# Will this change to a Trainium2 kernel pass its check?

The kernel runs 3 model parts in a row (unet, mamba780, pythia1b) on the 8 cores of one Trainium2 chip. It is written with Tile and Bass and kept as a source tree under src/, which a build step joins into one file. The check builds it, runs it in the instruction-level simulator with the race detector on, and compares the outputs with a reference. The source before the change passes.

## The change

~~~diff
--- a/src/common/arena.py
+++ b/src/common/arena.py
@@ -1,7 +1,7 @@
 from contextlib import contextmanager
 from src.common.kernel import BF, F32, P
 BASE, END = 16512, 229344
-SIZES = dict(CONST=8192, UW=33280, UG=23040, UA=19968, MO=9216, PK=49152, MA=27648, MW=28928, YT=7680, SPARE=5600)
+SIZES = dict(CONST=8192, UW=33280, UG=23040, UA=19968, MO=9216, PK=49152, MA=27648, MW=29568, YT=7680, SPARE=4960)
 START, _at = {}, BASE
 for _name, _size in SIZES.items():
     START[_name] = _at
--- /dev/null
+++ b/src/common/warm.py
@@ -0,0 +1,4 @@
+def warm(k, n, bank):
+    for _ in range(n):
+        k.pe.matmul(bank[:], k.sb["eye_bf"][:], k.sb["warm"][:])
+
--- a/src/mamba/config.py
+++ b/src/mamba/config.py
@@ -6,7 +6,7 @@
 CHUNKS = 10
 EXTRA = 4
 FOLD = ((0, 10, 128), (1, 11, 96), (8, 12, 16), (9, 13, 16))
-Z, U, BC, DT, WIDTH = 0, 384, 768, 1024, 1030
+Z, U, BC, DT, DT_END, WIDTH = 0, 384, 768, 1024, 1030, 1056
 EPS = 1e-5
 MASK = -(2.0**100)
 EIGHT = ("core_a", "core_b", "hbm")
--- a/src/mamba/prep.py
+++ b/src/mamba/prep.py
@@ -2,7 +2,7 @@
 from src.common.consts import repeat_table, second_table
 from src.common.kernel import ALU, BF
 from src.common.stream import RING, TURN, ring
-from src.mamba.config import FOLD, MASK
+from src.mamba.config import DT_END, FOLD, MASK
 from src.mamba.plan import L_BC, L_BCX, L_DT, L_DTX, L_U, L_UX, L_Z, L_ZX, vectors
 NVEC = 13
 def columns_begin(k):
@@ -56,11 +56,12 @@
     for i in (L_Z, L_ZX, L_U, L_UX, L_BC, L_BCX, L_DT, L_DTX):
         v.wait_ge(ring(k, i), TURN * (i // RING + 1))
     for ch in range(10):
-        v.tensor_scalar(s["win"][:, ch], s["win"][:, ch], s["gcol"][:, ch : ch + 1], None, ALU.mult).then_inc(k.sem("mp.w"), 1)
+        w = s["win"][:, ch, 0:DT_END]
+        v.tensor_scalar(w, w, s["gcol"][:, ch : ch + 1], None, ALU.mult).then_inc(k.sem("mp.w"), 1)
 def repeats(k):
     s, v = k.sb, k.dve
     v.wait_ge(k.sem("mp.w"), 10)
     for ch, x, rows in FOLD:
-        w = s["win"][0:rows, ch]
-        v.scalar_tensor_tensor(w, s["win"][0:rows, x], s["gcol"][0:rows, x : x + 1], w, ALU.mult, ALU.add).then_inc(k.sem("mp.w"), 1)
+        w = s["win"][0:rows, ch, 0:DT_END]
+        v.scalar_tensor_tensor(w, s["win"][0:rows, x, 0:DT_END], s["gcol"][0:rows, x : x + 1], w, ALU.mult, ALU.add).then_inc(k.sem("mp.w"), 1)
 
--- a/src/mamba/proj.py
+++ b/src/mamba/proj.py
@@ -1,5 +1,5 @@
 from src.common.exchange import arrival
-from src.mamba.config import CHUNKS, DT, MINE, WIDTH, Z
+from src.mamba.config import CHUNKS, DT, DT_END, MINE, Z
 from src.mamba.norm import GATHER
 def begin(k):
     for piece, value in (("A", 48), ("F", 96), ("B", 48)):
@@ -10,7 +10,7 @@
     s, pe = k.sb, k.pe
     for i in range(3):
         for ch in range(CHUNKS):
-            mm = pe.matmul(bank[:, 6 * i : 6 * i + 6], s["yT"][:, ch, 128 * i : 128 * i + 128], s["win"][:, ch, DT:WIDTH], start=(ch == 0), stop=(ch == 9))
+            mm = pe.matmul(bank[:, 6 * i : 6 * i + 6], s["yT"][:, ch, 128 * i : 128 * i + 128], s["win"][:, ch, DT:DT_END], start=(ch == 0), stop=(ch == 9))
     mm.then_inc(k.sem("mj.pe"), 1)
 def channels(k, bank, first):
     for ch in range(CHUNKS):
--- a/src/pythia/plan.py
+++ b/src/pythia/plan.py
@@ -8,7 +8,7 @@
 PLAN += pack("MA", 0, [("kp", (P, TOK, HEAD), BF)])
 PLAN += pack("UW", 0, [("wup", (P, CHUNKS, 128 * UP), BF)])
 PLAN += [("wdown", (P, UP, 2048), BF, "MW", 0), ("pwo", (P, 2, 2048), BF, "MW", 32768)]
-PLAN += pack("SPARE", 4352, [("prow", (NROWS, 128), BF), ("pcol", (P, NROWS), F32), ("rot", (64, 64), BF)])
+PLAN += pack("SPARE", 3712, [("prow", (NROWS, 128), BF), ("pcol", (P, NROWS), F32), ("rot", (64, 64), BF)])
 PLAN += pack("UA", 2560, [("xrow", (TOK, 128 * OWN), BF)])
 PLAN += pack("UA", 6400, [
     ("xh", (TOK, 128 * OWN), BF), ("xT", (P, CHUNKS, TOK), BF), ("ha", (P, CHUNKS, TOK), BF), ("hm", (P, CHUNKS, TOK), BF), ("pgain", (P, 4, CHUNKS, TOK), BF),
--- a/src/schedule.py
+++ b/src/schedule.py
@@ -1,6 +1,7 @@
 from src.common import arena, stream
 from src.common.exchange import PIECES, arrival, on_rank0_wait, sends_done
 from src.common.kernel import BF
+from src.common.warm import warm
 from src.common.tables import EXP, GELU, SILU, load_table
 from src.mamba import conv as m_conv, decay, gate, norm, output as m_output, plan as mamba, prep, proj, ssd
 from src.pythia import attention as p_attention, ffn, norm as p_norm, output as p_output, plan as pythia, prep as p_prep, qkv as p_qkv
@@ -17,24 +18,25 @@
     load.vectors(k)
     k.act.wait_ge(arrival(k, 0, "B"), 16)
     prep.dmas(k)
+    warm(k, 12, k.ps[7])
     conv.convolve1(k)
     after_gather(k, 0)
-    stream.issue(k, unet.L_C2, weights[unet.L_C2 : unet.EARLY])
-    stream.issue(k, pythia.L_KP, pythia.early(k))
+    stream.issue(k, unet.L_C2, weights[unet.L_C2 : unet.L_KS])
     conv.block2(k)
     prep.columns(k, k.ps[7])
     prep.diagonals(k)
     after_gather(k, 1)
-    stream.issue(k, unet.L_KS, weights[unet.EARLY :])
-    inputs = mamba.loads(k)
-    stream.issue(k, mamba.L_Z, inputs[0:2])
+    stream.issue(k, unet.L_KS, weights[unet.L_KS :])
+    stream.issue(k, pythia.L_KP, pythia.early(k))
+    warm(k, 12, k.ps[0])
     conv.convolve2(k)
     conv.block3(k)
     p_prep.dmas(k)
     after_gather(k, 2)
-    stream.issue(k, mamba.L_U, inputs[2:])
+    stream.issue(k, mamba.L_Z, mamba.loads(k))
     stream.issue(k, mamba.L_O, mamba.output_loads(k))
     stream.issue(k, pythia.L_K, pythia.resident(k, "k"))
+    warm(k, 14, k.ps[7])
     attention.run(k)
     conv.send(k, 3, "gB", 256)
     prep.gains(k)
@@ -42,66 +44,61 @@
     k.pe.wait_ge(k.sem("un.h"), 8)
     p_prep.columns(k, k.ps[5])
     p_prep.keys(k, (k.ps[0], k.ps[1]))
-    after_gather(k, 3)
-    stream.issue(k, pythia.L_Q, pythia.resident(k, "q"))
     output.project(k)
+    warm(k, 16, k.ps[7])
 def mamba_layer(k, y0):
     b = k.ps
     after_gather(k, 4)
-    stream.issue(k, pythia.L_V, pythia.resident(k, "vp"))
+    stream.issue(k, pythia.L_Q, pythia.resident(k, "qvp"))
     stream.issue(k, pythia.L_UP0, pythia.up(k, 0))
     stream.issue(k, pythia.L_UP1, pythia.up(k, 1))
     k.pe.wait_ge(k.sem("pk.ac"), 6)
     output.turn_rows(k)
     norm.squares(k)
     proj.begin(k)
-    got = output.send_rows(k, y0)
     proj.dt(k, b[0])
+    norm.sums(k, b[7])
     proj.channels(k, b[3], 384)
-    norm.sums(k, b[7])
-    for x in range(2):
-        proj.channels(k, b[1 + x], 768 + 128 * x)
+    proj.channels(k, b[1], 768)
+    decay.steps(k, b[0])
+    decay.cumulate(k, b[0])
+    decay.fades(k, 0, b[7])
+    proj.channels(k, b[2], 896)
+    decay.fades(k, 1, b[0])
     norm.spread(k, b[6])
-    decay.steps(k, b[0])
     m_conv.pad(k)
-    m_conv.scale(k, 2)
-    decay.cumulate(k, b[0])
-    for x in range(2):
+    for x in (2, 0, 1):
         m_conv.scale(k, x)
-    for m in (1, 2):
-        proj.channels(k, b[3 + m], 384 + 128 * m)
-    decay.fades(k, 0, b[7])
+    proj.channels(k, b[4], 512)
+    decay.fades(k, 2, b[7])
+    proj.channels(k, b[5], 640)
+    decay.fades(k, 3, b[0])
+    for x in (3, 4):
+        m_conv.scale(k, x)
+    m_conv.taps(k, 0)
+    decay.fades(k, 4, b[7])
+    m_conv.taps(k, 1)
     proj.gate(k, b[6], 2, "mn.dv", 2)
     gate.copy_z(k, 2, b[6])
-    for x in (3, 4):
-        m_conv.scale(k, x)
-    decay.fades(k, 1, b[0])
-    m_conv.taps(k, 0)
-    m_conv.taps(k, 1)
-    proj.gate(k, b[6], 1, "mg.z", 1)
-    decay.fades(k, 2, b[7])
-    gate.copy_z(k, 1, b[6])
-    m_conv.taps(k, 2)
-    decay.fades(k, 3, b[0])
-    proj.gate(k, b[6], 0, "mg.z", 2)
-    gate.copy_z(k, 0, b[6])
-    decay.fades(k, 4, b[7])
-    m_conv.taps(k, 3)
-    m_conv.taps(k, 4)
+    got = output.send_rows(k, y0)
+    for x in (2, 3, 4):
+        m_conv.taps(k, x)
     load_table(k, SILU)
     for x in range(5):
         m_conv.activate(k, x)
+    ssd.link(k, b[7])
+    proj.gate(k, b[6], 1, "mg.z", 1)
+    gate.copy_z(k, 1, b[6])
+    ssd.turn(k)
+    ssd.values(k)
     k.pe.wait_ge(k.sem("mf.ac"), 16)
     m_output.residual24(k, b[0])
-    k.pe.wait_ge(k.sem("mg.z"), 3)
-    m_output.residual(k, b[6])
+    proj.gate(k, b[6], 0, "mg.z", 2)
+    gate.copy_z(k, 0, b[6])
+    m_output.residual(k, b[3])
     k.sp.wait_ge(k.sem("mo.xp"), 1)
     k.sp.wait_ge(k.sem("mj.pe"), 9)
-    weights = pythia.last(k)
-    stream.issue(k, pythia.L_PO, weights[0:2])
-    ssd.link(k, b[7])
-    ssd.turn(k)
-    ssd.values(k)
+    stream.issue(k, pythia.L_PO, pythia.last(k)[0:2])
     gate.silu(k, 2)
     ssd.states(k, b[7], b[0])
     for c in (1, 0):
--- a/src/unet/load.py
+++ b/src/unet/load.py
@@ -34,6 +34,7 @@
     v.memset(s["ones_bf"][:], 1.0)
     v.memset(s["inv64"][:], 1.0 / 64)
     v.memset(s["neghalf"][:], -0.5)
+    v.memset(s["warm"][:], 0.0)
     v.memset(s["vec"][:, ZERO, :], 0.0)
     for g in ("gA", "gB"):
         v.memset(s[g][:, :, COL - 1 : COL], 0.0)
--- a/src/unet/plan.py
+++ b/src/unet/plan.py
@@ -48,12 +48,13 @@
     ("rec0", (P, 512), F32, "UA", 14944),
     ("rec1", (P, 128), F32, "UA", 16992),
     ("inv64", (P, 128), BF, "CONST", 3072),
+    ("warm", (P, 512), BF, "MA", 26496),
     ("neghalf", (P, 128), F32, "CONST", 3456),
     ("pt", (P, 2, 4, 512), BF, "UG", 0),
     ("ptc", (P, 4, 512), BF, "MA", 12288),
     ("yT", (P, CHUNKS, 384), BF, "YT", 0),
 ]
-L_C1, L_C2, L_Q, L_QS, L_K, EARLY, L_KS, L_V, L_VS, L_O = 0, 3, 6, 7, 8, 9, 10, 11, 12, 13
+L_C1, L_C2, L_Q, L_QS, L_K, L_KS, L_V, L_VS, L_O, EARLY = 0, 3, 6, 7, 8, 9, 10, 11, 12, 13
 LOADS = 14
 def _rows(dst, src):
     by = src.rearrange("(r q) n -> r q n", q=160)
~~~

## Review

The diff moves stream issues, resizes MW and SPARE, widens win to 1056 columns, adds warm matmuls and reorders mamba_layer. Most moved lines lie in src/schedule.py. What order of instructions and stream issues does the old schedule set in lines 1 to 80?

~~~text
$ cat -n src/schedule.py | sed -n '1,80p'
1	from src.common import arena, stream
2	from src.common.exchange import PIECES, arrival, on_rank0_wait, sends_done
3	from src.common.kernel import BF
4	from src.common.tables import EXP, GELU, SILU, load_table
5	from src.mamba import conv as m_conv, decay, gate, norm, output as m_output, plan as mamba, prep, proj, ssd
6	from src.pythia import attention as p_attention, ffn, norm as p_norm, output as p_output, plan as pythia, prep as p_prep, qkv as p_qkv
7	from src.unet import attention, conv, load, output, plan as unet
8	def after_gather(k, n):
9	    k.sp.wait_ge(arrival(k, n, "B"), 16 * (n // 2 + 1))
10	def unet_layer(k):
11	    load.dmas(k)
12	    weights = unet.loads(k)
13	    stream.issue(k, 0, weights[0 : unet.L_C2])
14	    load.turn(k)
15	    prep.columns_begin(k)
16	    conv.block1(k)
17	    load.vectors(k)
18	    k.act.wait_ge(arrival(k, 0, "B"), 16)
19	    prep.dmas(k)
20	    conv.convolve1(k)
21	    after_gather(k, 0)
22	    stream.issue(k, unet.L_C2, weights[unet.L_C2 : unet.EARLY])
23	    stream.issue(k, pythia.L_KP, pythia.early(k))
24	    conv.block2(k)
25	    prep.columns(k, k.ps[7])
26	    prep.diagonals(k)
27	    after_gather(k, 1)
28	    stream.issue(k, unet.L_KS, weights[unet.EARLY :])
29	    inputs = mamba.loads(k)
30	    stream.issue(k, mamba.L_Z, inputs[0:2])
31	    conv.convolve2(k)
32	    conv.block3(k)
33	    p_prep.dmas(k)
34	    after_gather(k, 2)
35	    stream.issue(k, mamba.L_U, inputs[2:])
36	    stream.issue(k, mamba.L_O, mamba.output_loads(k))
37	    stream.issue(k, pythia.L_K, pythia.resident(k, "k"))
38	    attention.run(k)
39	    conv.send(k, 3, "gB", 256)
40	    prep.gains(k)
41	    prep.repeats(k)
42	    k.pe.wait_ge(k.sem("un.h"), 8)
43	    p_prep.columns(k, k.ps[5])
44	    p_prep.keys(k, (k.ps[0], k.ps[1]))
45	    after_gather(k, 3)
46	    stream.issue(k, pythia.L_Q, pythia.resident(k, "q"))
47	    output.project(k)
48	def mamba_layer(k, y0):
49	    b = k.ps
50	    after_gather(k, 4)
51	    stream.issue(k, pythia.L_V, pythia.resident(k, "vp"))
52	    stream.issue(k, pythia.L_UP0, pythia.up(k, 0))
53	    stream.issue(k, pythia.L_UP1, pythia.up(k, 1))
54	    k.pe.wait_ge(k.sem("pk.ac"), 6)
55	    output.turn_rows(k)
56	    norm.squares(k)
57	    proj.begin(k)
58	    got = output.send_rows(k, y0)
59	    proj.dt(k, b[0])
60	    proj.channels(k, b[3], 384)
61	    norm.sums(k, b[7])
62	    for x in range(2):
63	        proj.channels(k, b[1 + x], 768 + 128 * x)
64	    norm.spread(k, b[6])
65	    decay.steps(k, b[0])
66	    m_conv.pad(k)
67	    m_conv.scale(k, 2)
68	    decay.cumulate(k, b[0])
69	    for x in range(2):
70	        m_conv.scale(k, x)
71	    for m in (1, 2):
72	        proj.channels(k, b[3 + m], 384 + 128 * m)
73	    decay.fades(k, 0, b[7])
74	    proj.gate(k, b[6], 2, "mn.dv", 2)
75	    gate.copy_z(k, 2, b[6])
76	    for x in (3, 4):
77	        m_conv.scale(k, x)
78	    decay.fades(k, 1, b[0])
79	    m_conv.taps(k, 0)
80	    m_conv.taps(k, 1)
~~~

What stands after line 80, in the rest of the mamba layer and in the pythia layer up to line 160?

~~~text
$ cat -n src/schedule.py | sed -n '81,160p'
81	    proj.gate(k, b[6], 1, "mg.z", 1)
82	    decay.fades(k, 2, b[7])
83	    gate.copy_z(k, 1, b[6])
84	    m_conv.taps(k, 2)
85	    decay.fades(k, 3, b[0])
86	    proj.gate(k, b[6], 0, "mg.z", 2)
87	    gate.copy_z(k, 0, b[6])
88	    decay.fades(k, 4, b[7])
89	    m_conv.taps(k, 3)
90	    m_conv.taps(k, 4)
91	    load_table(k, SILU)
92	    for x in range(5):
93	        m_conv.activate(k, x)
94	    k.pe.wait_ge(k.sem("mf.ac"), 16)
95	    m_output.residual24(k, b[0])
96	    k.pe.wait_ge(k.sem("mg.z"), 3)
97	    m_output.residual(k, b[6])
98	    k.sp.wait_ge(k.sem("mo.xp"), 1)
99	    k.sp.wait_ge(k.sem("mj.pe"), 9)
100	    weights = pythia.last(k)
101	    stream.issue(k, pythia.L_PO, weights[0:2])
102	    ssd.link(k, b[7])
103	    ssd.turn(k)
104	    ssd.values(k)
105	    gate.silu(k, 2)
106	    ssd.states(k, b[7], b[0])
107	    for c in (1, 0):
108	        gate.silu(k, c)
109	    ssd.inside(k, 2, b[4])
110	    ssd.carried(k, 2, b[7])
111	    gate.gate(k, 2, b[4])
112	    ssd.inside(k, 1, b[5])
113	    ssd.carried_pe(k, 1, b[0])
114	    ssd.inside(k, 0, b[3])
115	    gate.turn(k, 2, b[6])
116	    ssd.carried_dve(k, 1, b[0])
117	    on_rank0_wait(k, "un.rows", got)
118	    gate.send24(k)
119	    for c, bank, out in ((1, b[5], b[1]), (0, b[3], b[2])):
120	        gate.gate(k, c, bank)
121	        gate.turn(k, c, out)
122	    k.pe.wait_ge(k.sem("mg.out"), 1)
123	    m_output.last24(k, b[4])
124	    p_prep.gains(k)
125	    k.sp.wait_ge(k.sem("un.own"), 16)
126	    m_output.hand_over(k)
127	def pythia_layer(k, y1):
128	    b = k.ps
129	    load_table(k, EXP)
130	    k.pool.wait_ge(k.sem("mo.r"), 32)
131	    gate.send(k)
132	    k.sp.wait_ge(k.sem("mg.r"), 32)
133	    stream.issue(k, pythia.L_DN1, pythia.last(k)[2:])
134	    p_output.begin(k)
135	    p_norm.statistics(k)
136	    p_norm.turn(k, "xh", b[3], "pn.dv", 7)
137	    p_norm.affine(k, 0, "ha", b[3])
138	    p_norm.affine(k, 1, "hm", b[3])
139	    for i, bank in enumerate((b[1], b[2], b[6])):
140	        p_qkv.project(k, i, bank)
141	    p_qkv.finish(k, (b[1], b[2], b[6]), b[0])
142	    p_attention.scores(k, b[4], b[5])
143	    p_attention.softmax(k, b[5])
144	    ffn.up(k, b[7], range(0, 4))
145	    p_attention.turn(k, b[0], b[3])
146	    p_attention.mix(k, b[1])
147	    ffn.up(k, b[7], range(4, 8))
148	    load_table(k, GELU)
149	    ffn.gelu(k, b[7])
150	    p_norm.turn(k, "xrow", b[4], "mo.r", 32)
151	    p_norm.residual(k, b[4])
152	    m_output.project(k, 2, b[5])
153	    p_output.partial(k, b[6])
154	    for c in (2, 1, 0):
155	        m_output.block_scale(k, c)
156	    p_output.send(k, b[6])
157	    p_output.reduce_dve(k)
158	    m_output.project(k, 1, b[2])
159	    p_output.rows(k, b[0])
160	    m_output.project(k, 0, b[3])
~~~

Lines 1 to 160 gave the order: the old file sends rows right after proj.begin, and waits mg.z at 3 before residual. The hazards are the warm matmuls on banks 0 and 7, and the dropped mg.z wait with the moved bank users. For the second, the dropped mg.z wait and the later copies of z matter. What do copy_z, silu, gate, turn and send24 in src/mamba/gate.py wait for and increment?

~~~text
$ cat -n src/mamba/gate.py | sed -n '1,52p'
1	from src.common.kernel import ACT, ALU, BF
2	from src.mamba.config import MINE
3	def copy_z(k, c, bank):
4	    k.act.wait_ge(k.sem("mj.pe"), 9 - c)
5	    k.act.wait_ge(k.sem("mn.pool"), 1)
6	    k.act.activation(k.sb["sz"][:, c], bank[:, 0:MINE], ACT.Identity, scale=k.sb["rst"][:, c : c + 1]).then_inc(k.sem("mg.z"), 1)
7	def silu(k, c):
8	    k.act.wait_ge(k.sem("mg.z"), 3 - c)
9	    k.act.activation(k.sb["sz"][:, c], k.sb["sz"][:, c], ACT.Silu).then_inc(k.sem("mg.ac"), 1)
10	def gate(k, c, bank):
11	    s, v, a = k.sb, k.dve, k.act
12	    v.wait_ge(k.sem("ms.pe"), 10 - 2 * c)
13	    v.wait_ge(k.sem("mg.ac"), 3 - c)
14	    y = bank[:, 0:MINE]
15	    if c:
16	        v.wait_ge(k.sem("ms.dv"), 14 - c)
17	        v.tensor_tensor(s["ysum"][:, c - 1], y, s["ysum"][:, c - 1], ALU.add).then_inc(k.sem("mg.dv"), 1)
18	        v.wait_ge(k.sem("mg.dv"), 3 - c)
19	        y = s["ysum"][:, c - 1]
20	    v.tensor_tensor(s["mg"][:, c], y, s["sz"][:, c], ALU.mult).then_inc(k.sem("mg.out"), 1)
21	    a.wait_ge(k.sem("mg.out"), 3 - c)
22	    if c < 2:
23	        a.wait_ge(k.sem("mg.sq"), 2 - c)
24	    a.activation(s["sqj"][:], s["mg"][:, c], ACT.Square, accum_out=s["ssq"][:, c : c + 1]).then_inc(k.sem("mg.sq"), 1)
25	def turn(k, c, bank):
26	    s, pe, v, n = k.sb, k.pe, k.dve, 3 - c
27	    b = bank[:].bitcast(BF)
28	    pe.wait_ge(k.sem("mg.out"), n)
29	    for m in range(3):
30	        mm = pe.transpose(b[:, 128 * m : 128 * m + 128], s["mg"][:, c, 128 * m : 128 * m + 128], s["eye_bf"][:])
31	    mm.then_inc(k.sem("mg.pe"), 1)
32	    v.wait_ge(k.sem("mg.pe"), n)
33	    src = b[:, 0:384].rearrange("p (m t) -> p m t", m=3)
34	    gain = s["gcol"][:, 14:17].unsqueeze(2)
35	    if c == 2:
36	        v.tensor_tensor(s["gT24"][:], src[:, :, 104:128], gain.to_broadcast([128, 3, 24]), ALU.mult).then_inc(k.sem("mg.t"), 1)
37	    v.tensor_tensor(s["gT"][:, :, 128 * c : 128 * c + 128], src, gain.to_broadcast([128, 3, 128]), ALU.mult).then_inc(k.sem("mg.t"), 1)
38	def send24(k):
39	    s, p = k.sb, k.pool
40	    how = dict(remote_sem=k.sem("mg.r24"), local_sem=k.sem("mg.l"))
41	    p.wait_ge(k.sem("mg.sq"), 1)
42	    p.remote_dma_broadcast_einops(s["ssg24"][:].unsqueeze(2), s["ssq"][104:128, 2:3], repeat="R p i -> S p R i", **how)
43	    p.wait_ge(k.sem("mg.t"), 1)
44	    dst = s["G24"][:].rearrange("p (r m) t -> p r (m t)", r=8)
45	    p.remote_dma_broadcast_einops(dst, s["gT24"][:].rearrange("p m t -> p (m t)"), repeat="R p f -> S p R f", **how)
46	def send(k):
47	    s, p = k.sb, k.pool
48	    how = dict(remote_sem=k.sem("mg.r"), local_sem=k.sem("mg.l"))
49	    p.wait_ge(k.sem("mg.t"), 4)
50	    p.wait_ge(k.sem("mg.sq"), 3)
51	    p.remote_dma_broadcast_einops(s["ssg"][:], s["ssq"][:], repeat="R p i -> S p R i", **how)
52	    p.remote_dma_broadcast_einops(s["G"][:], s["gT"][:], repeat="R p m t -> S p (R m) t", **how)
~~~

Residual moves from bank 6 to bank 3 and ssd.link, turn and values move ahead of residual24. Which banks, waits and counts do turn, values, link, inside and carried in src/mamba/ssd.py use?

~~~text
$ cat -n src/mamba/ssd.py | sed -n '1,77p'
1	from src.common.kernel import ALU, BF
2	from src.mamba.config import HEAD, HEADS, MINE
3	def heads(ap):
4	    return ap.rearrange("p (h e) -> p h e", h=HEADS)
5	def over(col, c, n):
6	    return col[:, HEADS * c : HEADS * c + HEADS].unsqueeze(2).to_broadcast([128, HEADS, n])
7	def link(k, bank):
8	    s, pe, a, v = k.sb, k.pe, k.act, k.dve
9	    pe.wait_ge(k.sem("mc.ac"), 2)
10	    for c in range(3):
11	        t = slice(128 * c, 128 * c + 128)
12	        mm = pe.matmul(bank[:, t], s["putT"][:, t], s["getT"][:, t])
13	    mm.then_inc(k.sem("ms.pe"), 1)
14	    a.wait_ge(k.sem("ms.pe"), 1)
15	    a.copy(s["link"][:], bank[:, 0:384]).then_inc(k.sem("ms.ac"), 1)
16	    v.wait_ge(k.sem("ms.ac"), 1)
17	    for c in range(3):
18	        v.wait_ge(k.sem("mf.ac"), 6 * c + 6)
19	        e = s["E"][:, 6 * c : 6 * c + 6]
20	        v.tensor_tensor(e, e, s["link"][:, 128 * c : 128 * c + 128].unsqueeze(1).to_broadcast([128, HEADS, 128]), ALU.mult).then_inc(k.sem("ms.dv"), 1)
21	def turn(k):
22	    s, pe, sp = k.sb, k.pe, k.sem("ms.pe")
23	    b4, b5, eye = k.ps[4][:].bitcast(BF), k.ps[5][:].bitcast(BF), s["eye_bf"]
24	    pe.wait_ge(k.sem("mc.ac"), 5)
25	    for c in range(3):
26	        for m in range(3):
27	            dst = (b4[:, 512 * c : 512 * c + 384] if c < 2 else b5[:, 0:384])[:, 128 * m : 128 * m + 128]
28	            mm = pe.transpose(dst, s["valT"][:, m, 128 * c : 128 * c + 128], eye[:])
29	        if c == 1:
30	            mm.then_inc(sp, 1)
31	    for c in range(2):
32	        mm = pe.transpose(b5[:, 512 + 128 * c : 640 + 128 * c], s["putT"][:, 128 * c : 128 * c + 128], eye[:])
33	    mm.then_inc(sp, 1)
34	def values(k):
35	    s, v, a, sp, dv = k.sb, k.dve, k.act, k.sem("ms.pe"), k.sem("ms.dv")
36	    b4, b5 = k.ps[4][:].bitcast(BF), k.ps[5][:].bitcast(BF)
37	    a.wait_ge(sp, 3)
38	    a.copy(s["put2"][:].rearrange("p c n -> p (c n)"), b5[:, 512:768]).then_inc(k.sem("ms.ac"), 1)
39	    v.wait_ge(sp, 2)
40	    for c in range(2):
41	        v.tensor_tensor(heads(s["vald"][:, c]), heads(b4[:, 512 * c : 512 * c + 384]), over(s["dt"], c, HEAD), ALU.mult).then_inc(dv, 1)
42	    v.wait_ge(k.sem("md.ac"), 7)
43	    for c in range(2):
44	        v.wait_ge(dv, 4 + c)
45	        v.tensor_tensor(heads(s["vald2"][:, c]), heads(s["vald"][:, c]), over(s["de"], c, HEAD), ALU.mult).then_inc(dv, 1)
46	    v.wait_ge(k.sem("ms.ac"), 2)
47	    v.tensor_tensor(heads(s["vald"][:, 2]), heads(b5[:, 0:384]), over(s["dt"], 2, HEAD), ALU.mult).then_inc(dv, 1)
48	def states(k, bank1, bank2):
49	    s, pe, v, sp, dv = k.sb, k.pe, k.dve, k.sem("ms.pe"), k.sem("ms.dv")
50	    pe.wait_ge(dv, 7)
51	    pe.wait_ge(k.sem("ms.ac"), 2)
52	    for c, bank in enumerate((bank1, bank2)):
53	        pe.matmul(bank[:, 0:MINE], s["put2"][:, c], s["vald2"][:, c]).then_inc(sp, 1)
54	    v.wait_ge(sp, 4)
55	    v.tensor_copy(s["S1"][:], bank1[:, 0:MINE]).then_inc(dv, 1)
56	    v.tensor_tensor(heads(s["Rb"][:]), heads(bank1[:, 0:MINE]), over(s["et"], 1, HEAD), ALU.mult).then_inc(dv, 1)
57	    v.wait_ge(sp, 5)
58	    v.wait_ge(dv, 10)
59	    v.tensor_tensor(s["S2"][:], s["Rb"][:], bank2[:, 0:MINE], ALU.add).then_inc(dv, 1)
60	def inside(k, c, bank):
61	    s, pe = k.sb, k.pe
62	    pe.wait_ge(k.sem("ms.dv"), 8)
63	    for m in range(3):
64	        pe.matmul(bank[:, 128 * m : 128 * m + 128], s["valT"][:, m, 128 * c : 128 * c + 128], s["dskip"][:, m], start=(m == 0), stop=False, skip_group_check=True)
65	    for h in range(HEADS):
66	        mm = pe.matmul(bank[:, HEAD * h : HEAD * h + HEAD], s["E"][:, 6 * c + h], s["vald"][:, c, HEAD * h : HEAD * h + HEAD],
67	                       start=False, stop=(h == HEADS - 1), skip_group_check=True)
68	    mm.then_inc(k.sem("ms.pe"), 1)
69	def carried_pe(k, c, bank):
70	    k.pe.wait_ge(k.sem("ms.dv"), 11)
71	    k.pe.matmul(bank[:, 0:MINE], k.sb["getT"][:, 128 * c : 128 * c + 128], k.sb["S2" if c == 2 else "S1"][:]).then_inc(k.sem("ms.pe"), 1)
72	def carried_dve(k, c, bank):
73	    k.dve.wait_ge(k.sem("ms.pe"), 11 - 2 * c)
74	    k.dve.tensor_tensor(heads(k.sb["ysum"][:, c - 1]), heads(bank[:, 0:MINE]), over(k.sb["er"], c, HEAD), ALU.mult).then_inc(k.sem("ms.dv"), 1)
75	def carried(k, c, bank):
76	    carried_pe(k, c, bank)
77	    carried_dve(k, c, bank)
~~~

The residual and row hand-over decide the hazard of the moved bank users. Which waits and semaphores do residual24, residual, hand_over and project in src/mamba/output.py use?

~~~text
$ cat -n src/mamba/output.py | sed -n '1,78p'
1	from src.common.exchange import to_rank0
2	from src.common.kernel import ALU, AXIS, BF
3	from src.common.stream import RING, TURN, ring
4	from src.mamba.config import EPS, INNER, OUT, OUT_A, OUT_B
5	from src.mamba.plan import L_O
6	PICK = (0, 1, 8, 9)
7	def residual(k, bank):
8	    s, pe = k.sb, k.pe
9	    for c in range(3):
10	        for i, ch in enumerate(PICK):
11	            mm = pe.matmul(bank[:, OUT_B * c : OUT_B * c + OUT_B], s["yT"][:, ch, 128 * c : 128 * c + 128], s["sel"][:, i], start=(i == 0), stop=(i == 3))
12	    mm.then_inc(k.sem("mo.xp"), 1)
13	    k.dve.wait_ge(k.sem("mo.xp"), 1)
14	    k.dve.tensor_copy(s["xb"][:].rearrange("p c n -> p (c n)"), bank[:, 0 : 3 * OUT_B]).then_inc(k.sem("mo.x"), 1)
15	def residual24(k, bank):
16	    s, pe, b, eye = k.sb, k.pe, bank[:].bitcast(BF), k.sb["eye_bf"]
17	    pe.transpose(b[0:24, 0:128], s["x0"][:, 360:384], eye[:])
18	    pe.transpose(b[0:24, 128:160], s["x1"][64:96, 104:128], eye[64:96, 64:96])
19	    for i, ch in enumerate(PICK):
20	        mm = pe.matmul(bank[0:24, 128 : 128 + OUT_B], s["yT"][:, ch, 360:384], s["sel"][:, i], start=(i == 0), stop=(i == 3))
21	    mm.then_inc(k.sem("mo.pe24"), 1)
22	    v = k.dve
23	    v.wait_ge(k.sem("mo.pe24"), 1)
24	    v.tensor_copy(s["x24"][:, 0:OUT_A], b[0:24, 0:OUT_A])
25	    v.tensor_copy(s["x24"][:, OUT_A:OUT], bank[0:24, 128 : 128 + OUT_B]).then_inc(k.sem("mo.dv24"), 1)
26	def scale(k, out, sums, dv, value, pool):
27	    v = k.dve
28	    v.tensor_reduce(out, sums, AXIS.X, ALU.add).then_inc(dv, 1)
29	    v.wait_ge(dv, value - 1)
30	    v.tensor_scalar(out, out, 1.0 / INNER, EPS, ALU.mult, ALU.add).then_inc(dv, 1)
31	    k.pool.wait_ge(dv, value)
32	    k.pool.tensor_tensor(out, out, k.sb["neghalf"][0 : out.shape[0], 0:1], ALU.pow).then_inc(pool, 1)
33	def last24(k, bank):
34	    s, pe, v = k.sb, k.pe, k.dve
35	    pe.wait_ge(ring(k, L_O), TURN * (L_O // RING + 1))
36	    pe.wait_ge(k.sem("mg.r24"), 32)
37	    for kk in range(24):
38	        mm = pe.matmul(bank[0:24, 0:OUT], s["G24"][:, kk], s["wom"][:, kk], start=(kk == 0), stop=(kk == 23))
39	    mm.then_inc(k.sem("mo.pe24"), 1)
40	    v.wait_ge(k.sem("mg.r24"), 32)
41	    scale(k, s["rs24"][:], s["ssg24"][:], k.sem("mo.dv24"), 3, k.sem("mo.pool24"))
42	    v.wait_ge(k.sem("mo.pool24"), 1)
43	    v.wait_ge(k.sem("mo.pe24"), 2)
44	    v.scalar_tensor_tensor(s["y24"][:], bank[0:24, 0:OUT], s["rs24"][:], s["x24"][:], ALU.mult, ALU.add).then_inc(k.sem("mo.dv24"), 1)
45	def hand_over(k):
46	    p, x, y = k.pool, k.sb["xrow"], k.sb["y24"]
47	    p.wait_ge(k.sem("mo.dv24"), 4)
48	    how = dict(remote_sem=k.sem("mo.r"), local_sem=k.sem("mg.l"), repeat="R p c -> S p (R c)")
49	    p.remote_dma_broadcast_einops(x[:, 0 : 8 * OUT_A], y[:, 0:OUT_A], **how)
50	    p.remote_dma_broadcast_einops(x[:, 8 * OUT_A :], y[:, OUT_A:OUT], **how)
51	def block_scale(k, c):
52	    k.dve.wait_ge(k.sem("mg.r"), 32)
53	    scale(k, k.sb["rs"][:, c : c + 1], k.sb["ssg"][:, :, c], k.sem("mo.dv"), 6 - 2 * c, k.sem("mo.pool"))
54	def project(k, c, bank):
55	    s, pe = k.sb, k.pe
56	    pe.wait_ge(k.sem("mg.r"), 32)
57	    for kk in range(24):
58	        mm = pe.matmul(bank[:, 0:OUT], s["G"][:, kk, 128 * c : 128 * c + 128], s["wom"][:, kk], start=(kk == 0), stop=(kk == 23))
59	    mm.then_inc(k.sem("mo.pe"), 1)
60	def evacuate(k, c, bank):
61	    s, v, n = k.sb, k.dve, 3 - c
62	    rs = s["rs"][:, c : c + 1]
63	    v.wait_ge(k.sem("mo.x"), 1)
64	    v.wait_ge(k.sem("mo.pool"), n)
65	    v.wait_ge(k.sem("mo.pe"), n)
66	    v.scalar_tensor_tensor(s["y1a"][:, c], bank[:, 0:OUT_A], rs, s["xt"][:, c], ALU.mult, ALU.add)
67	    v.scalar_tensor_tensor(s["y1b"][:, c], bank[:, OUT_A:OUT], rs, s["xb"][:, c], ALU.mult, ALU.add).then_inc(k.sem("mo.y"), 1)
68	def rows(k, dram):
69	    a, b = k.sb["y1a"][:], k.sb["y1b"][:]
70	    out = dram.rearrange("(i p) c -> p i c", p=128)
71	    first = 8 * OUT_A
72	    def moves(r):
73	        return [(out[:, :, OUT_A * r : OUT_A * r + OUT_A], a), (out[:, :, first + OUT_B * r : first + OUT_B * r + OUT_B], b)]
74	    k.pool.wait_ge(k.sem("mo.y"), 3)
75	    k.sp.wait_ge(k.sem("mo.y"), 3)
76	    for dst, src in moves(0):
77	        k.sp.dma_start(out=dst, in_=src).then_inc(k.sem("mo.own"), 16)
78	    return to_rank0(k, moves, "mo.rows")
~~~

The read lines raise one sharp hazard: ssd.py line 50 lets states rewrite bank 0 on ms.dv at 7, while the moved residual24 reads bank 0 on the vector engine after values. Over the whole of src/, which lines name ms.dv, mo.dv24, mo.pe24, ms.ac or mo.x, since one of them on the tensor engine could order residual24's read of bank 0 before states?

~~~text
$ grep -rnE '"(ms\.dv|mo\.dv24|mo\.pe24|ms\.ac|mo\.x)"' src
src/mamba/output.py:14:    k.dve.tensor_copy(s["xb"][:].rearrange("p c n -> p (c n)"), bank[:, 0 : 3 * OUT_B]).then_inc(k.sem("mo.x"), 1)
src/mamba/output.py:21:    mm.then_inc(k.sem("mo.pe24"), 1)
src/mamba/output.py:23:    v.wait_ge(k.sem("mo.pe24"), 1)
src/mamba/output.py:25:    v.tensor_copy(s["x24"][:, OUT_A:OUT], bank[0:24, 128 : 128 + OUT_B]).then_inc(k.sem("mo.dv24"), 1)
src/mamba/output.py:39:    mm.then_inc(k.sem("mo.pe24"), 1)
src/mamba/output.py:41:    scale(k, s["rs24"][:], s["ssg24"][:], k.sem("mo.dv24"), 3, k.sem("mo.pool24"))
src/mamba/output.py:43:    v.wait_ge(k.sem("mo.pe24"), 2)
src/mamba/output.py:44:    v.scalar_tensor_tensor(s["y24"][:], bank[0:24, 0:OUT], s["rs24"][:], s["x24"][:], ALU.mult, ALU.add).then_inc(k.sem("mo.dv24"), 1)
src/mamba/output.py:47:    p.wait_ge(k.sem("mo.dv24"), 4)
src/mamba/output.py:63:    v.wait_ge(k.sem("mo.x"), 1)
src/mamba/gate.py:16:        v.wait_ge(k.sem("ms.dv"), 14 - c)
src/mamba/ssd.py:15:    a.copy(s["link"][:], bank[:, 0:384]).then_inc(k.sem("ms.ac"), 1)
src/mamba/ssd.py:16:    v.wait_ge(k.sem("ms.ac"), 1)
src/mamba/ssd.py:20:        v.tensor_tensor(e, e, s["link"][:, 128 * c : 128 * c + 128].unsqueeze(1).to_broadcast([128, HEADS, 128]), ALU.mult).then_inc(k.sem("ms.dv"), 1)
src/mamba/ssd.py:35:    s, v, a, sp, dv = k.sb, k.dve, k.act, k.sem("ms.pe"), k.sem("ms.dv")
src/mamba/ssd.py:38:    a.copy(s["put2"][:].rearrange("p c n -> p (c n)"), b5[:, 512:768]).then_inc(k.sem("ms.ac"), 1)
src/mamba/ssd.py:46:    v.wait_ge(k.sem("ms.ac"), 2)
src/mamba/ssd.py:49:    s, pe, v, sp, dv = k.sb, k.pe, k.dve, k.sem("ms.pe"), k.sem("ms.dv")
src/mamba/ssd.py:51:    pe.wait_ge(k.sem("ms.ac"), 2)
src/mamba/ssd.py:62:    pe.wait_ge(k.sem("ms.dv"), 8)
src/mamba/ssd.py:70:    k.pe.wait_ge(k.sem("ms.dv"), 11)
src/mamba/ssd.py:74:    k.dve.tensor_tensor(heads(k.sb["ysum"][:, c - 1]), heads(bank[:, 0:MINE]), over(k.sb["er"], c, HEAD), ALU.mult).then_inc(k.sem("ms.dv"), 1)
~~~

No tensor engine wait on mo.dv24 or mo.x appeared in the complete list. Does src/common/kernel.py wrap the engines so that a bank access inserts a wait by itself, which would close the bank 0 hazard?

~~~text
$ cat -n src/common/kernel.py | sed -n '1,27p'
1	from concourse import mybir
2	BF, F32 = mybir.dt.bfloat16, mybir.dt.float32
3	ACT = mybir.ActivationFunctionType
4	ALU = mybir.AluOpType
5	AXIS = mybir.AxisListType
6	P = 128
7	CORES = 8
8	class Placed(dict):
9	    touched = frozenset()
10	    def __getitem__(self, name):
11	        self.touched = self.touched | {name}
12	        return super().__getitem__(name)
13	class Kernel:
14	    def __init__(self, tc, ins, outs):
15	        nc = tc.nc
16	        self.tc, self.nc = tc, nc
17	        self.ins, self.outs = {n: x[:] for n, x in ins.items()}, [x[:] for x in outs]
18	        self.pe, self.act, self.dve, self.pool, self.sp = nc.tensor, nc.scalar, nc.vector, nc.gpsimd, nc.sync
19	        self.sb, self.ps, self.sems, self._rank = Placed(), Placed(), {}, {}
20	    def sem(self, name):
21	        if name not in self.sems:
22	            self.sems[name] = self.tc.alloc_semaphore(name.replace(".", "_"))
23	        return self.sems[name]
24	    def rank(self, eng):
25	        if id(eng) not in self._rank:
26	            self._rank[id(eng)] = eng.partition_id()
27	        return self._rank[id(eng)]
~~~

kernel.py lines 16 to 18 hand out plain engines. For the warm matmuls, src/unet/load.py holds the memset that the diff extends with warm. Which engine writes it, and does anything let the tensor engine wait for it before the first warm matmul?

~~~text
$ cat -n src/unet/load.py | sed -n '1,77p'
1	from concourse import bass
2	from src.common.kernel import ALU, BF
3	from src.common.tables import SILU, load_table
4	from src.common.consts import first_table
5	from src.unet.config import COL, POS, S1, TIME, VECTORS, ZERO
6	NV = len(VECTORS)
7	def dmas(k):
8	    s, ins, ld, lv = k.sb, k.ins, k.sem("in.x"), k.sem("in.v")
9	    table = k.nc.inline_tensor(first_table(), name="first_table")
10	    k.act.dma_start(out=s["eye"][:], in_=table[:, 0:128]).then_inc(ld, 16)
11	    k.pool.remote_dma_hostgen_rebase()
12	    k.sp.dma_start(out=s["xt"][:], in_=ins["unet_x"].rearrange("(i p) c -> p i c", p=128)).then_inc(ld, 16)
13	    k.sp.dma_start(out=s["groups_f"][:], in_=table[:, 128:640]).then_inc(k.sem("in.g"), 16)
14	    for i, name in enumerate(VECTORS):
15	        row = ins[f"unet_{name}"]
16	        row = row if name == "time" else row.unsqueeze(0)
17	        k.act.dma_start(out=s["vrow"][i : i + 1, :], in_=row).then_inc(k.sem("in.v1") if i < 2 else lv, 16)
18	    load_table(k, SILU)
19	    odd = k.rank(k.act) % 2
20	    for i, x in enumerate("qk"):
21	        row = ins[f"unet_b_{x}"].unsqueeze(0)
22	        k.act.dma_start(out=s["brow"][2 * i : 2 * i + 1, :], in_=row[:, bass.ds(odd * 192, 128)]).then_inc(lv, 16)
23	        for half in (0, 64):
24	            k.act.dma_start(out=s["brow"][2 * i + 1 : 2 * i + 2, half : half + 64], in_=row[:, 128:192]).then_inc(lv, 16)
25	    row = ins["unet_b_v"].unsqueeze(0)
26	    k.act.dma_start(out=s["brv"][:, 0:128], in_=row[:, bass.ds(odd * 192, 128)]).then_inc(lv, 16)
27	    k.act.dma_start(out=s["brv"][:, 128:160], in_=row[:, bass.ds(odd * 32 + 128, 32)]).then_inc(lv, 16)
28	def four(k, n):
29	    src = k.sb["vrow"][0:n, 128:160].unsqueeze(1).to_broadcast([n, 4, 32])
30	    return k.dve.tensor_copy(k.sb["vrow4"][0:n].rearrange("p (j c) -> p j c", j=4), src)
31	def turn(k):
32	    s, v, pe = k.sb, k.dve, k.pe
33	    ld, dv, tp = k.sem("in.x"), k.sem("in.dv"), k.sem("in.pe")
34	    v.memset(s["ones_bf"][:], 1.0)
35	    v.memset(s["inv64"][:], 1.0 / 64)
36	    v.memset(s["neghalf"][:], -0.5)
37	    v.memset(s["vec"][:, ZERO, :], 0.0)
38	    for g in ("gA", "gB"):
39	        v.memset(s[g][:, :, COL - 1 : COL], 0.0)
40	        v.memset(s[g][:, :, COL + POS : COL + POS + 1], 0.0)
41	    v.wait_ge(ld, 32)
42	    v.tensor_copy(s["eye_bf"][:], s["eye"][:]).then_inc(dv, 1)
43	    v.wait_ge(k.sem("in.v1"), 32)
44	    four(k, 2).then_inc(dv, 1)
45	    wide, fold, cols, eye = k.ps[0][:].bitcast(BF), k.ps[1][:].bitcast(BF), k.ps[2][:].bitcast(BF), s["eye_bf"]
46	    pe.wait_ge(dv, 1)
47	    for i in range(4):
48	        pe.transpose(wide[:, 128 * i : 128 * i + 128], s["xt"][:, i, 0:128], eye[:])
49	    for i in range(4):
50	        mm = pe.transpose(fold[32 * i : 32 * i + 32, 0:128], s["xt"][:, i, 128:160], eye[:], tile_position=(0, 32 * i))
51	    mm.then_inc(tp, 1)
52	    pe.wait_ge(dv, 2)
53	    pe.transpose(cols[:, 0:2], s["vrow"][0:2, 0:128], eye[0:2, 0:2])
54	    pe.transpose(cols[:, 16:18], s["vrow4"][0:2], eye[0:2, 0:2]).then_inc(tp, 1)
55	    v.wait_ge(tp, 2)
56	    for tile in range(2):
57	        v.tensor_copy(s["vec"][:, 0:2, tile], cols[:, 16 * tile : 16 * tile + 2]).then_inc(dv, 1)
58	    v.wait_ge(k.sem("in.g"), 16)
59	    v.tensor_copy(s["groups"][:], s["groups_f"][:]).then_inc(dv, 1)
60	def vectors(k):
61	    s, v, pe, dv, tp = k.sb, k.dve, k.pe, k.sem("in.dv"), k.sem("in.pe")
62	    cols, eye = k.ps[2][:].bitcast(BF), s["eye_bf"]
63	    v.wait_ge(k.sem("in.v"), 16 * (NV - 2 + 8))
64	    four(k, NV).then_inc(dv, 1)
65	    pe.wait_ge(dv, 6)
66	    pe.transpose(cols[:, 0:NV], s["vrow"][0:NV, 0:128], eye[0:NV, 0:NV])
67	    pe.transpose(cols[:, 16 : 16 + NV], s["vrow4"][0:NV], eye[0:NV, 0:NV])
68	    pe.transpose(cols[:, 32:36], s["brow"][:], eye[0:4, 0:4])
69	    pe.matmul(k.ps[3][:, 0:160], s["ones_bf"][0:1, :], s["brv"][:]).then_inc(tp, 1)
70	    v.wait_ge(tp, 3)
71	    for tile in range(2):
72	        v.tensor_copy(s["vec"][:, 2:NV, tile], cols[:, 16 * tile + 2 : 16 * tile + NV]).then_inc(dv, 1)
73	    v.tensor_copy(s["bcol"][:], cols[:, 32:36])
74	    v.tensor_copy(s["bvb"][:], k.ps[3][:, 0:160]).then_inc(dv, 1)
75	    v.wait_ge(dv, 9)
76	    v.tensor_scalar(s["bcol"][:, 0:2], s["bcol"][:, 0:2], 0.125, None, ALU.mult)
77	    v.tensor_tensor(s["vec"][:, S1], s["vec"][:, S1], s["vec"][:, TIME], ALU.add).then_inc(dv, 1)
~~~

load.py writes warm before in.dv rises, likely ordered. Three warm runs stand just before convolve1, convolve2 and attention.run, and a fourth stands after output.project. Which banks does src/unet/conv.py use, and who reads them?

~~~text
$ cat -n src/unet/conv.py | sed -n '1,78p'
1	from src.common.exchange import PIECES, arrival, gather160
2	from src.common.groupnorm import DVE_STEPS, combine, moments
3	from src.common.kernel import ACT, ALU, BF
4	from src.common.stream import RING, TURN, ring
5	from src.unet.config import B1, B2, BA, CHUNKS, COL, CUT, G1, G2, GA, S1, S2, ZERO
6	from src.unet.plan import L_C1, L_C2
7	def convolve(k, c, w, first, g, wide, fold):
8	    pe, cv = k.pe, k.sem("un.cv")
9	    def taps(chunks, a, b, begin, end):
10	        for j in range(3):
11	            i = first + j
12	            pe.wait_ge(ring(k, i), TURN * (i // RING + 1))
13	            for ch in chunks:
14	                at = COL - 1 + j
15	                mm = pe.matmul(wide[:, a:b], w[:, ch, j, 0:128], g[:, ch, at + a : at + b], start=(begin and j + ch == 0),
16	                               stop=(end and j == 2 and ch == 7), skip_group_check=True)
17	        return mm
18	    pe.wait_ge(arrival(k, c, "A"), 16)
19	    taps(range(8), 0, 256, True, False)
20	    pe.wait_ge(arrival(k, c, "F"), 32)
21	    taps((8, 9), 0, 512, False, False)
22	    pe.wait_ge(arrival(k, c, "B"), 16)
23	    taps(range(8), 256, 512, False, True).then_inc(cv, 1)
24	    for j in range(3):
25	        for ch in range(CHUNKS):
26	            for q in range(4):
27	                at = COL - 1 + j + 128 * q
28	                mm = pe.matmul(fold[32 * q : 32 * q + 32, 0:128], w[:, ch, j, 128:160], g[:, ch, at : at + 128],
29	                               start=(j + ch == 0), stop=(j * CHUNKS + ch == 29), tile_position=(0, 32 * q))
30	    mm.then_inc(cv, 1)
31	def activate(k, n, src0, src1, func):
32	    s, a, h = k.sb, k.act, k.sem("un.h")
33	    if n:
34	        a.wait_ge(k.sem("agl"), PIECES * n)
35	    a.wait_ge(k.sem("gn.dv"), DVE_STEPS * n + 18)
36	    a.activation(s["h0"][:], src0, func, bias=s["gn_bi"][:, 0:1], scale=s["gn_sc"][:, 0:1]).then_inc(h, 1)
37	    a.wait_ge(k.sem("gn.dv"), DVE_STEPS * n + 19)
38	    a.activation(s["h1"][:], src1, func, bias=s["gn_bi"][:, 1:2], scale=s["gn_sc"][:, 1:2]).then_inc(h, 1)
39	def send(k, n, buf, cut):
40	    k.pool.wait_ge(k.sem("un.h"), 2 * n + 2)
41	    gather160(k, n, k.sb[buf], COL, k.sb["h0"][:], k.sb["h1"], cut)
42	def block1(k):
43	    s, vec, v, a = k.sb, k.sb["vec"], k.dve, k.act
44	    wide, fold = k.ps[0][:].bitcast(BF)[:, 0:512], k.ps[1][:].bitcast(BF)[:, 0:128]
45	    v.wait_ge(k.sem("in.dv"), 5)
46	    moments(k, 0, 0, wide, vec[:, ZERO])
47	    moments(k, 0, 1, fold, vec[:, ZERO])
48	    combine(k, 0, vec[:, G1], vec[:, B1], vec[:, ZERO])
49	    a.wait_ge(k.sem("gn.dv"), 7)
50	    a.copy(s["x0"][:], wide)
51	    a.copy(s["x1"][:], fold)
52	    activate(k, 0, wide, fold, ACT.Silu)
53	    send(k, 0, "gA", CUT)
54	def convolve1(k):
55	    convolve(k, 0, k.sb["wc1"], L_C1, k.sb["gA"], k.ps[4], k.ps[5])
56	def block2(k):
57	    vec, v, cv = k.sb["vec"], k.dve, k.sem("un.cv")
58	    wide, fold = k.ps[4][:], k.ps[5][:, 0:128]
59	    v.wait_ge(k.sem("in.dv"), 10)
60	    for a, src in enumerate((wide, fold)):
61	        v.wait_ge(cv, 1 + a)
62	        moments(k, 1, a, src, vec[:, S1])
63	    combine(k, 1, vec[:, G2], vec[:, B2], vec[:, S1])
64	    activate(k, 1, wide, fold, ACT.Silu)
65	    send(k, 1, "gB", CUT)
66	def convolve2(k):
67	    convolve(k, 1, k.sb["wc2"], L_C2, k.sb["gB"], k.ps[2], k.ps[3])
68	def block3(k):
69	    s, vec, v, cv, dv = k.sb, k.sb["vec"], k.dve, k.sem("un.cv"), k.sem("un.res")
70	    v.wait_ge(k.sem("un.h"), 2)
71	    for a, (out, bank, x) in enumerate((("xn0", k.ps[2][:], "x0"), ("xn1", k.ps[3][:, 0:128], "x1"))):
72	        v.wait_ge(cv, 3 + a)
73	        v.scalar_tensor_tensor(s[out][:], bank, vec[:, S2, a : a + 1], s[x][:], ALU.add, ALU.add).then_inc(dv, 1)
74	        v.wait_ge(dv, 1 + a)
75	        moments(k, 2, a, s[out][:], vec[:, ZERO])
76	    combine(k, 2, vec[:, GA], vec[:, BA], vec[:, ZERO])
77	    activate(k, 2, s["xn0"][:], s["xn1"][:], ACT.Identity)
78	    send(k, 2, "gA", 256)
~~~

For the warm banks, which banks does src/common/groupnorm.py use in combine, and who reads them?

~~~text
$ cat -n src/common/groupnorm.py | sed -n '1,46p'
1	from src.common.kernel import ALU
2	DVE_STEPS = 19
3	EPS, SIZE = 1e-6, 40
4	def moments(k, n, a, src, shift):
5	    v, dv, at = k.dve, k.sem("gn.dv"), DVE_STEPS * n + 6 * a
6	    st, mv, hi, lo = k.sb["gn_st"][:, 6 * a : 6 * a + 6], k.sb["gn_mv"], k.sb["gn_hi"], k.sb["gn_lo"]
7	    two = slice(2 * a, 2 * a + 2)
8	    mean, var = mv[:, 2 * a : 2 * a + 1], mv[:, 2 * a + 1 : 2 * a + 2]
9	    v.bn_stats(st, src).then_inc(dv, 1)
10	    v.wait_ge(dv, at + 1)
11	    v.bn_aggr(mv[:, two], st).then_inc(dv, 1)
12	    v.wait_ge(dv, at + 2)
13	    v.tensor_tensor(mean, mean, shift[:, a : a + 1], ALU.add).then_inc(dv, 1)
14	    v.wait_ge(dv, at + 3)
15	    v.scalar_tensor_tensor(var, mean, mean, var, ALU.mult, ALU.add).then_inc(dv, 1)
16	    v.wait_ge(dv, at + 4)
17	    v.tensor_copy(hi[:, two], mv[:, two]).then_inc(dv, 1)
18	    v.wait_ge(dv, at + 5)
19	    v.tensor_tensor(lo[:, two], mv[:, two], hi[:, two], ALU.subtract).then_inc(dv, 1)
20	    k.pe.wait_ge(dv, at + 6)
21	    bank = k.ps[6]
22	    for b in range(2):
23	        block = k.sb["groups"][:, (2 * a + b) * 128 : (2 * a + b + 1) * 128]
24	        for term in (hi, lo):
25	            mm = k.pe.matmul(bank[:, 2 * b : 2 * b + 2], block, term[:, two], start=(a + b == 0 and term is hi),
26	                             stop=(a == 1 and term is lo), skip_group_check=True)
27	    if a:
28	        mm.then_inc(k.sem("gn.pe"), 1)
29	def combine(k, n, gain, bias, shift):
30	    v, dv, at = k.dve, k.sem("gn.dv"), DVE_STEPS * n + 12
31	    gm, sc, bi, ms = (k.sb[x] for x in ("gn_gm", "gn_sc", "gn_bi", "gn_ms"))
32	    mean, e2 = gm[:, 0:4:2], gm[:, 1:4:2]
33	    v.wait_ge(k.sem("gn.pe"), n + 1)
34	    v.tensor_scalar(gm[:], k.ps[6][:, 0:4], 1.0 / SIZE, None, ALU.mult).then_inc(dv, 1)
35	    v.wait_ge(dv, at + 1)
36	    v.tensor_tensor(sc[:], mean, mean, ALU.mult).then_inc(dv, 1)
37	    v.wait_ge(dv, at + 2)
38	    v.scalar_tensor_tensor(sc[:], e2, EPS, sc[:], ALU.add, ALU.subtract).then_inc(dv, 1)
39	    k.pool.wait_ge(dv, at + 3)
40	    k.pool.tensor_tensor(sc[:], sc[:], k.sb["neghalf"][:, 0:2], ALU.pow).then_inc(k.sem("gn.pool"), 1)
41	    v.tensor_tensor(ms[:], shift, mean, ALU.subtract).then_inc(dv, 1)
42	    v.wait_ge(k.sem("gn.pool"), n + 1)
43	    v.tensor_tensor(sc[:], sc[:], gain, ALU.mult).then_inc(dv, 1)
44	    v.wait_ge(dv, at + 5)
45	    for a in range(2):
46	        v.scalar_tensor_tensor(bi[:, a : a + 1], ms[:, a : a + 1], sc[:, a : a + 1], bias[:, a : a + 1], ALU.mult, ALU.add).then_inc(dv, 1)
~~~

Groupnorm uses bank 6. prep.columns is given bank 7 before the second and third warm runs; which engine reads that bank in src/mamba/prep.py, and which later tensor engine waits cover that read?

~~~text
$ cat -n src/mamba/prep.py | sed -n '1,65p'
1	from concourse import bass
2	from src.common.consts import repeat_table, second_table
3	from src.common.kernel import ALU, BF
4	from src.common.stream import RING, TURN, ring
5	from src.mamba.config import FOLD, MASK
6	from src.mamba.plan import L_BC, L_BCX, L_DT, L_DTX, L_U, L_UX, L_Z, L_ZX, vectors
7	NVEC = 13
8	def columns_begin(k):
9	    k.dve.memset(k.sb["prow"][:], 0.0)
10	    k.dve.memset(k.sb["mvrow"][:], 0.0).then_inc(k.sem("mp.dv"), 1)
11	def dmas(k):
12	    ld = k.sem("mp.ld")
13	    table = k.nc.inline_tensor(second_table(MASK), name="second_table")
14	    pick = k.nc.inline_tensor(repeat_table().reshape(8 * 128, 128), name="repeat_table")
15	    k.act.wait_ge(k.sem("mp.dv"), 1)
16	    for dst, src, slow in vectors(k):
17	        k.act.dma_start(out=dst, in_=src, allow_slow_non_contiguous=slow).then_inc(ld, 16)
18	    k.act.dma_start(out=k.sb["tri"][:], in_=table[:, 0:128]).then_inc(ld, 16)
19	    k.act.dma_start(out=k.sb["ones_f"][:], in_=table[:, 128:256]).then_inc(ld, 16)
20	    k.act.dma_start(out=k.sb["mask_f"][:], in_=table[:, 256:768]).then_inc(ld, 16)
21	    mine = pick[bass.ds(k.rank(k.act) * 128, 128), :]
22	    k.act.dma_start(out=k.sb["selx"][:].rearrange("p i n -> p (i n)"), in_=mine).then_inc(ld, 16)
23	def columns(k, bank):
24	    s, pe, v, tp, dv = k.sb, k.pe, k.dve, k.sem("mp.pe"), k.sem("mp.dv")
25	    eye, b = s["eye_bf"], bank[:].bitcast(BF)
26	    pe.wait_ge(k.sem("mp.ld"), 16 * (NVEC + 4))
27	    pe.transpose(b[:, 0:17], s["mvrow"][:], eye[0:17, 0:17])
28	    for m in range(5):
29	        pe.transpose(b[:, 32 + 4 * m : 36 + 4 * m], s["trow"][:, 128 * m : 128 * m + 128], eye[0:4, 0:4])
30	    pe.matmul(bank[:, 64:82], s["ones_bf"][0:1, :], s["brow3"][:]).then_inc(tp, 1)
31	    v.memset(s["wcol"][:], 1.0)
32	    v.wait_ge(tp, 1)
33	    v.tensor_copy(s["mask4"][:], s["mask_f"][:]).then_inc(dv, 1)
34	    v.tensor_copy(s["gcol"][:], b[:, 0:17]).then_inc(dv, 1)
35	    v.tensor_copy(s["tapc"][:], b[:, 32:52]).then_inc(dv, 1)
36	    v.tensor_copy(s["b18"][:], bank[:, 64:82]).then_inc(dv, 1)
37	    v.wait_ge(dv, 5)
38	    v.tensor_copy(s["skc"][0:64, :], s["b18"][0:64, 12:18:2])
39	    v.tensor_copy(s["skc"][64:128, :], s["b18"][64:128, 13:18:2]).then_inc(dv, 1)
40	    v.wait_ge(dv, 6)
41	    v.memset(s["wcol"][:, 0:1], 2.0)
42	    v.memset(s["wcol"][0:96, 1:2], 2.0)
43	    v.memset(s["wcol"][0:16, 8:10], 2.0)
44	    v.tensor_copy(s["tri_bf"][:], s["tri"][:])
45	    v.tensor_copy(s["sel"][:], s["selx"][:]).then_inc(dv, 1)
46	def diagonals(k):
47	    s, v = k.sb, k.dve
48	    v.wait_ge(k.sem("mp.dv"), 7)
49	    for i in range(20):
50	        v.tensor_scalar(s["dg"][:, i], s["eye_bf"][:], s["tapc"][:, i : i + 1], None, ALU.mult)
51	    for m in range(3):
52	        mm = v.tensor_scalar(s["dskip"][:, m], s["eye_bf"][:], s["skc"][:, m : m + 1], None, ALU.mult)
53	    mm.then_inc(k.sem("mp.dv"), 1)
54	def gains(k):
55	    s, v = k.sb, k.dve
56	    for i in (L_Z, L_ZX, L_U, L_UX, L_BC, L_BCX, L_DT, L_DTX):
57	        v.wait_ge(ring(k, i), TURN * (i // RING + 1))
58	    for ch in range(10):
59	        v.tensor_scalar(s["win"][:, ch], s["win"][:, ch], s["gcol"][:, ch : ch + 1], None, ALU.mult).then_inc(k.sem("mp.w"), 1)
60	def repeats(k):
61	    s, v = k.sb, k.dve
62	    v.wait_ge(k.sem("mp.w"), 10)
63	    for ch, x, rows in FOLD:
64	        w = s["win"][0:rows, ch]
65	        v.scalar_tensor_tensor(w, s["win"][0:rows, x], s["gcol"][0:rows, x : x + 1], w, ALU.mult, ALU.add).then_inc(k.sem("mp.w"), 1)
~~~

Columns' bank 7 reads precede gn.dv waits. For the warm banks, which bank does the end of src/unet/attention.py use, and is bank 7 read by another engine after the score stages, with what wait on the tensor engine?

~~~text
$ cat -n src/unet/attention.py | sed -n '80,143p'
80	    for bank in (0, 1):
81	        for head in range(2):
82	            val = k.sb["ones_bf"][:, 0:64] if bank else k.sb["v0"][:, rt, 64 * head : 64 * head + 64]
83	            mm = k.pe.matmul(k.ps[bank][64 * head : 64 * head + 64, :], val, k.sb["pt"][:, head, rt], start=(rt == 0), stop=(rt == 3),
84	                             tile_position=(0, 64 * head))
85	    if rt == 3:
86	        mm.then_inc(k.sem("un.st"), 1)
87	def mix_shared(k):
88	    k.pe.wait_ge(k.sem("un.ex"), 14)
89	    for rt in range(4):
90	        for bank, val in ((6, k.sb["v0"][:, rt, 128:160]), (7, k.sb["ones_bf"][:, 0:32])):
91	            for j in range(4):
92	                mm = k.pe.matmul(k.ps[bank][32 * j : 32 * j + 32, 0:128], val, k.sb["ptc"][:, rt, 128 * j : 128 * j + 128],
93	                                 start=(rt == 0), stop=(rt == 3), tile_position=(0, 32 * j))
94	    mm.then_inc(k.sem("un.st"), 1)
95	def normalize(k, i):
96	    a, v, s = k.act, k.dve, k.sb
97	    rec, mixed, sums, h = (("rec0", k.ps[0][:], k.ps[1][:], "h0"), ("rec1", k.ps[6][:, 0:128], k.ps[7][:, 0:128], "h1"))[i]
98	    ln = k.sem("un.ln")
99	    a.wait_ge(k.sem("un.st"), 9 + i)
100	    a.activation(s[rec][:], sums, ACT.Ln).then_inc(ln, 1)
101	    a.wait_ge(ln, 1 + i)
102	    a.activation(s[rec][:], s[rec][:], ACT.Exp, scale=-1.0).then_inc(k.sem("un.nm"), 1)
103	    v.wait_ge(k.sem("un.nm"), 1 + i)
104	    if i == 0:
105	        v.wait_ge(k.sem("agl"), PIECES * 3)
106	    v.tensor_tensor(s[h][:], mixed, s[rec][:], ALU.mult).then_inc(k.sem("un.h"), 1)
107	def run(k):
108	    load_table(k, EXP_LN)
109	    qkv.query(k)
110	    qkv.key(k)
111	    qkv.shared_query(k)
112	    qkv.evacuate(k)
113	    score(k, 0)
114	    score(k, 1)
115	    qkv.shared_key(k)
116	    score(k, 2)
117	    qkv.value(k, (0, 1))
118	    score(k, 3)
119	    qkv.value(k, (2, 3))
120	    for t in range(4):
121	        maximum(k, t)
122	    qkv.evacuate_value(k)
123	    score(k, 4)
124	    minus_max(k, k.ps[0], ((0, 0, range(4)), (64, 1, range(4))), 8)
125	    k.act.wait_ge(k.sem("un.st"), 1)
126	    k.act.copy(k.sb["mrow"][:], k.ps[0][:]).then_inc(k.sem("un.ex"), 1)
127	    own(k, 0)
128	    own(k, 1)
129	    score(k, 5)
130	    maximum(k, 4)
131	    maximum(k, 5)
132	    own(k, 2)
133	    minus_max(k, k.ps[6], ((0, 2, (0, 1)), (64, 2, (2, 3))), 12)
134	    own(k, 3)
135	    mix_own(k, 0)
136	    mix_own(k, 1)
137	    shared(k, 0)
138	    mix_own(k, 2)
139	    shared(k, 1)
140	    mix_own(k, 3)
141	    normalize(k, 0)
142	    mix_shared(k)
143	    normalize(k, 1)
~~~

attention.py drains bank 7 before un.h reaches 8, so the fourth warm run is ordered after that read. Does the run report the unordered bank 0 access?

## Verdict

1. Memory: MW grows by 640 bytes and SPARE shrinks by 640, with the SPARE pack in pythia/plan.py moved by 640, so absolute places of prow, pcol and rot stay.
2. Warm banks: eye_bf's in.dv wait (load.py lines 42, 46) follows the memset; bank 7 reads precede un.h at 8 (attention.py line 106, schedule.py line 42). Bank 0 in the second warm run is likely covered by arrival 0.
3. Residual on bank 3 is covered: inside(0) follows carried, which waits ms.dv at 11 (ssd.py line 70), and the residual copy precedes those vector steps.
4. Bank 0 decides. Before, residual24's vector reads (output.py lines 24, 25) stood ahead of link and values, so ms.dv at 7 in states (ssd.py line 50) implied them done.
5. Now those reads stand after values, which raises ms.dv to 8. The tensor engine's second matmul in states rewrites bank 0 after ms.dv at 7 and ms.ac at 2. The list of mo.dv24 users shows no tensor engine wait. The raises of mg.z come from the scalar engine and carry no later vector step.
6. The read and the rewrite are unordered: a data race.

Forecast: data race.

## The check

~~~text
tile_stack_unet_mamba780_pythia1b.py: 35 modules, 1701 lines
E   concourse.bass_interp.WorkerRaceCondition: Worker process crashed during simulation: 1 (exit code 1), 2 (exit code 1), 3 (exit code 1), 4 (exit code 1), 5 (exit code 1), 6 (exit code 1), 7 (exit code 1), 8 (exit code 1)
E   Worker 1 raised bass_rust.PsumBankConflict: PSUM bank conflict (core 0): DVE READ(bank0) and the earlier PE WRITE(bank0) both use PSUM bank 0, partitions 0-31, and nothing orders them: the earlier instruction is PE instruction #1011 and engine DVE is only synchronized with PE instructions through #987. Two engines may not access one 2048-byte PSUM bank within the same 32-partition quadrant at the same time, reads included and whether or not their bytes overlap (here partitions 0-127 on PE and 0-23 on DVE): the bank is one single-ported RAM per partition and the hardware does not arbitrate. On trn2 the NEFF runs to completion and NRT reports TRAINIUM_NC_ERROR_TYPE_PSUM_COLLISION (NRT_EXEC_COMPLETED_WITH_ERR, code 1004), a colliding read can return corrupted data and a colliding Activation or DVE write is mostly dropped; measured for every pairing of a PE write, an Activation read or write and a DVE read or write in one block, clean across quadrants and across banks. Order the two with a semaphore wait, or put them on different banks. (neuron-cc's scheduler fences such pairs, in a 
E   Prior Instruction I-2310 :  PE Matmult out=[dt.float32@bank0_set:[[512, 128], [1, 384]]] in=[dt.bfloat16@timed_kernel/vald2_158_set+384:[[768, 128], [1, 384]], dt.bfloat16@timed_kernel/put2_165_set+128:[[256, 128], [1, 128]]] start_tensor_calc=True stop_tensor_calc=True tile_size=(128, 128) tile_position=(0, 0)  update:S[ms_pe]++1 layer=timed_kernel
E   Current Instruction I-2265 : DVE TensorCopy wait:S[mo_pe24]>=1 out=[dt.bfloat16@timed_kernel/x24_172_set:[[192, 24], [1, 160]]] in=[dt.bfloat16@bank0_set:[[1024, 24], [1, 160]]]  layer=timed_kernel
E   Prior WRITE AP: PhysicalAccessPattern(ap=[[512, 128], [1, 384]], offset=0, dtype=dt.float32, dynamic_ap_info=None, memref='bank0', memsetref='bank0_set', shape_register=None, bass_ap=None)
E   Current READ AP: PhysicalAccessPattern(ap=[[1024, 24], [1, 160]], offset=0, dtype=dt.bfloat16, dynamic_ap_info=None, memref='bank0', memsetref='bank0_set', shape_register=None, bass_ap=None)
E   Prior Instruction Traceback:
E     File "test_sim_stack_unet_mamba780_pythia1b.py", line 1161, in test_tile_stack_unet_mamba780_pythia1b
E       _rtest()
E     File "test_sim_stack_unet_mamba780_pythia1b.py", line 867, in test_tile_stack_unet_mamba780_pythia1b
E       _ret = tile_stack_unet_mamba780_pythia1b_kernel(tc, ins, outs)
E     File "src/main.py:9, in tile_stack_unet_mamba780_pythia1b_kernel
E       schedule__run(common_kernel__Kernel(tc, ins, outs))
E     File "src/schedule.py:176, in schedule__run
E       schedule__mamba_layer(k, y0)
E     File "src/schedule.py:103, in schedule__mamba_layer
E       mamba_ssd__states(k, b[7], b[0])
E     File "src/mamba/ssd.py:53, in mamba_ssd__states
E       pe.matmul(bank[:, 0:mamba_config__MINE], s["put2"][:, c], s["vald2"][:, c]).then_inc(sp, 1)
E   Current Instruction Traceback:
E     File "test_sim_stack_unet_mamba780_pythia1b.py", line 1161, in test_tile_stack_unet_mamba780_pythia1b
E       _rtest()
E     File "test_sim_stack_unet_mamba780_pythia1b.py", line 867, in test_tile_stack_unet_mamba780_pythia1b
E       _ret = tile_stack_unet_mamba780_pythia1b_kernel(tc, ins, outs)
E     File "src/main.py:9, in tile_stack_unet_mamba780_pythia1b_kernel
E       schedule__run(common_kernel__Kernel(tc, ins, outs))
E     File "src/schedule.py:176, in schedule__run
E       schedule__mamba_layer(k, y0)
E     File "src/schedule.py:95, in schedule__mamba_layer
E       mamba_output__residual24(k, b[0])
E     File "src/mamba/output.py:24, in mamba_output__residual24
E       v.tensor_copy(s["x24"][:, 0:mamba_config__OUT_A], b[0:24, 0:mamba_config__OUT_A])
E   (The other workers' errors are in this exception's `raised`, and on stderr.)
1 failed
~~~

## Finding the cause

The run did report the unordered bank 0 access: the states matmul of ssd.py line 53 and the residual24 copy of output.py line 24. Which lines of the changed schedule stand between both calls, and does the states call occur once there?

~~~text
$ cat -n src/schedule.py | sed -n '76,128p'
76	    for x in (3, 4):
77	        m_conv.scale(k, x)
78	    m_conv.taps(k, 0)
79	    decay.fades(k, 4, b[7])
80	    m_conv.taps(k, 1)
81	    proj.gate(k, b[6], 2, "mn.dv", 2)
82	    gate.copy_z(k, 2, b[6])
83	    got = output.send_rows(k, y0)
84	    for x in (2, 3, 4):
85	        m_conv.taps(k, x)
86	    load_table(k, SILU)
87	    for x in range(5):
88	        m_conv.activate(k, x)
89	    ssd.link(k, b[7])
90	    proj.gate(k, b[6], 1, "mg.z", 1)
91	    gate.copy_z(k, 1, b[6])
92	    ssd.turn(k)
93	    ssd.values(k)
94	    k.pe.wait_ge(k.sem("mf.ac"), 16)
95	    m_output.residual24(k, b[0])
96	    proj.gate(k, b[6], 0, "mg.z", 2)
97	    gate.copy_z(k, 0, b[6])
98	    m_output.residual(k, b[3])
99	    k.sp.wait_ge(k.sem("mo.xp"), 1)
100	    k.sp.wait_ge(k.sem("mj.pe"), 9)
101	    stream.issue(k, pythia.L_PO, pythia.last(k)[0:2])
102	    gate.silu(k, 2)
103	    ssd.states(k, b[7], b[0])
104	    for c in (1, 0):
105	        gate.silu(k, c)
106	    ssd.inside(k, 2, b[4])
107	    ssd.carried(k, 2, b[7])
108	    gate.gate(k, 2, b[4])
109	    ssd.inside(k, 1, b[5])
110	    ssd.carried_pe(k, 1, b[0])
111	    ssd.inside(k, 0, b[3])
112	    gate.turn(k, 2, b[6])
113	    ssd.carried_dve(k, 1, b[0])
114	    on_rank0_wait(k, "un.rows", got)
115	    gate.send24(k)
116	    for c, bank, out in ((1, b[5], b[1]), (0, b[3], b[2])):
117	        gate.gate(k, c, bank)
118	        gate.turn(k, c, out)
119	    k.pe.wait_ge(k.sem("mg.out"), 1)
120	    m_output.last24(k, b[4])
121	    p_prep.gains(k)
122	    k.sp.wait_ge(k.sem("un.own"), 16)
123	    m_output.hand_over(k)
124	def pythia_layer(k, y1):
125	    b = k.ps
126	    load_table(k, EXP)
127	    k.pool.wait_ge(k.sem("mo.r"), 32)
128	    gate.send(k)
~~~

Lines 89 to 103 answer: between residual24 at line 95 and the single states call at line 103 stand gate, copy_z, residual, sync engine waits, loads and silu, none waiting on mo.dv24 for the tensor engine. Does a tensor engine wait for mo.dv24 at 1 before states let the check pass?

The message names a PSUM bank conflict on bank 0: the states matmul at ssd.py line 53 writes it, and the vector copy of residual24 at output.py line 24 reads it, unordered. states waits for ms.dv at 7 and ms.ac at 2 (ssd.py lines 50 and 51). Before the change residual24 stood ahead of link and values, so its two vector copies came before the steps that raise ms.dv to 7. The change put residual24 after values (schedule.py lines 93 and 95), so ms.dv reaches 8 before these copies. The tensor engine then passes line 96 with mg.z at 2, which the scalar engine raises, and rewrites bank 0 while the copies may still be due. Moving link, turn and values ahead of residual24 set it off.

~~~diff
--- a/src/schedule.py
+++ b/src/schedule.py
@@ -100,6 +100,7 @@
     k.sp.wait_ge(k.sem("mj.pe"), 9)
     stream.issue(k, pythia.L_PO, pythia.last(k)[0:2])
     gate.silu(k, 2)
+    k.pe.wait_ge(k.sem("mo.dv24"), 1)
     ssd.states(k, b[7], b[0])
     for c in (1, 0):
         gate.silu(k, c)
~~~

The check likely passes. The tensor engine reaches the new wait after issuing residual24's and residual's matmuls, and the first raise of mo.dv24 follows both copies out of bank 0, which need mo.pe24 at 1 and values' finished steps, so no cycle is expected and no further race is known.

~~~text
tile_stack_unet_mamba780_pythia1b.py: 35 modules, 1702 lines
Relative error of output 0 in the simulator: 2.764e-03
Relative error of output 1 in the simulator: 4.613e-03
Relative error of output 2 in the simulator: 5.408e-03
1 passed
~~~

## Why

In the changed src/schedule.py, residual24 stands after values and before states. In src/mamba/output.py (lines 24 and 25) the vector engine copies bank 0 into x24; in src/mamba/ssd.py (line 53) the second states matmul of the tensor engine rewrites bank 0 after waits for ms.dv at 7 and ms.ac at 2. Link and values raise both counts ahead of those copies, so neither covers them. The first run reported a PsumBankConflict between that matmul and the copy of line 24; with one tensor engine wait for mo.dv24 at 1 added before states, the check passed. In the versions shown here, the bank 0 rewrite held where the copies preceded the vector steps raising ms.dv to 7 or where the tensor engine waited for mo.dv24, and failed with neither.

Read before the verdict: src/schedule.py:1-80, src/schedule.py:81-160, src/mamba/gate.py:1-52, src/mamba/ssd.py:1-77, src/mamba/output.py:1-78, src/common/kernel.py:1-27, src/unet/load.py:1-77, src/unet/conv.py:1-78, src/common/groupnorm.py:1-46, src/mamba/prep.py:1-65, src/unet/attention.py:80-143.
